# Will this change to a Trainium2 kernel pass its check?

The kernel runs 3 model parts in a row (tinyllama, hgrn, minicpm2) on the 8 cores of one Trainium2 chip. It is written with Tile and Bass and kept as a source tree under src/, which a build step joins into one file. The check builds it, runs it in the instruction-level simulator with the race detector on, and compares the outputs with a reference. The source before the change passes.

## The change

~~~diff
--- a/src/schedule.py
+++ b/src/schedule.py
@@ -135,6 +135,7 @@
     m_ffn.ffn_in(cx, m)
     m_ffn.ffn_out(cx, m)
     cx.exchange.finish()
+    cx.nc.sync.wait_ge(cx.pe.sem, 9999)
 def finished(cx, done, h, m):
     for x, mark in [(h.p.y0all[i], h.y0all[i]) for i in range(3)] + [(h.p.y1all[i], h.y1all[i]) for i in range(3)] + [(m.p.y2all, m.y2all)]:
         cx.arena.retire([x], [mark])
~~~

## Review

The diff adds one line in src/schedule.py after cx.exchange.finish(): a wait by nc.sync on cx.pe.sem for 9999. What stands before and after the new wait, and in what context are cx.nc and cx.pe used there?

~~~text
$ cat -n src/schedule.py | sed -n '90,149p'
90	    h.glu_done = t.glu_done
91	    h.trail_free = [t.down[2]]
92	    h_gates.join_columns(cx, h)
93	    gates, h_x1s, h_ins = ([f(cx, h, i) for i in three] for f in (h_gates.gates, h_output.finish, h_in.ffn_in))
94	    part = cx.exchange.ends("part")
95	    weave(gates[0], y0s[1])
96	    step(y0s[2])
97	    weave(gates[1], y0s[2])
98	    h.msg_free = cx.exchange.ends("y0")
99	    h.flow_free = [t.y0[2]]
100	    run(h_output.output(cx, h, 0, 0, *part))
101	    run(h_output.output(cx, h, 1, 1, *part))
102	    run(gates[2])
103	    step(h_x1s[0])
104	    weave(h_output.output(cx, h, 2, 0, *cx.exchange.ends("s0")), h_x1s[0])
105	    step(h_x1s[1])
106	    weave(h_ins[0], h_x1s[1])
107	    step(h_x1s[2])
108	    weave(h_out.ffn_out(cx, h, 0, 1, *cx.exchange.ends("s1")), h_x1s[2])
109	    run(h_ins[1])
110	    run(h_out.ffn_out(cx, h, 1, 0, *cx.exchange.ends("s2")))
111	    h_out.finish(cx, h, 0)
112	    run(h_ins[2])
113	    h_out.send_rows(cx, h, 0)
114	    cx.arena.retire([*t.p.mixed, *t.p.x1all, t.p.wide_junk, *h.p.y0T, *h.p.x1all], cx.progress())
115	    run(h_out.ffn_out(cx, h, 2, 1, *cx.exchange.ends("half0")))
116	    m.hidden_free = cx.pe.now()
117	    cx.stream.free("wd2", m.hidden_free)
118	    keys = m_cache.turn_keys(cx, m)
119	    for _ in range(5):
120	        step(keys)
121	    h_out.finish(cx, h, 1)
122	    h_out.finish(cx, h, 2)
123	    m.y1 = h.y1[2]
124	    m.early_free = [h.x1[2]]
125	    m_entry.entry(cx, m)
126	    m.seen["x"] = m.xall
127	    m_project.clear_queries(cx, m)
128	    run(keys)
129	    h_out.send_rows(cx, h, 1)
130	    h_out.send_rows(cx, h, 2)
131	    m_project.project(cx, m)
132	    m_scores.scores(cx, m)
133	    m_values.values(cx, m)
134	    m_output.output(cx, m)
135	    m_ffn.ffn_in(cx, m)
136	    m_ffn.ffn_out(cx, m)
137	    cx.exchange.finish()
138	def finished(cx, done, h, m):
139	    for x, mark in [(h.p.y0all[i], h.y0all[i]) for i in range(3)] + [(h.p.y1all[i], h.y1all[i]) for i in range(3)] + [(m.p.y2all, m.y2all)]:
140	        cx.arena.retire([x], [mark])
141	    for x in [*cx.arena.placed, *(b.tensor for b in cx.arena.banks)]:
142	        for mark in cx.arena.retired.get(x.name, cx.progress()):
143	            done.setdefault((mark.sem, mark.value), []).append(x[:])
144	def stores(cx, h, m):
145	    nc, outs = cx.nc, cx.outs
146	    with cx.tc.manual_schedule(engines={EngineType.SP}):
147	        for i in range(3):
148	            y0 = outs[0][128 * i : 128 * i + 128, :]
149	            nc.sync.dma_start(out=y0[:, 0:NEXT_D].rearrange("t (c n) -> t c n", c=8), in_=h.p.y0all[i][:, :, 0:NEXT])
~~~

The new wait is the last statement after line 137, before finished at 138, and cx.nc is used at line 145 as the builder; lines 90 to 137 do not define cx.pe. From the diff's names wait_ge and cx.pe.sem: where does src/ define the pe object, its sem, and where else are waits issued or counted?

~~~text
$ grep -rnE 'wait_ge|\.pe\b *=|\.pe\.sem|\bpe=|Clock\(|class .*|\.then_inc|sem_clear|alloc_semaphore' src
src/minicpm2/weights.py:23:    sem = cx.tc.alloc_semaphore("minicpm2_rotary")
src/minicpm2/weights.py:25:        nc.gpsimd.dma_start(out=p.cs[:, j, :], in_=ins[n].rearrange("o e -> (o e)").partition_broadcast(N)).then_inc(sem, 16)
src/common/arena.py:12:class Bank:
src/common/arena.py:15:class Ring:
src/common/arena.py:22:class Arena:
src/common/stream.py:2:class Load:
src/common/stream.py:11:class Pad:
src/common/stream.py:14:class Gate:
src/common/stream.py:17:class Stream:
src/common/stream.py:22:        self.sems = [cx.tc.alloc_semaphore(f"stream{k}") for k in range(self.SEMS)]
src/common/stream.py:60:                nc.sync.dma_start(out=part(x.tile), in_=source).then_inc(self.sems[k], 16)
src/common/order.py:3:class Progress:
src/common/order.py:5:        self.sem, self.count = tc.alloc_semaphore(name), 0
src/common/order.py:7:        inst.then_inc(self.sem, 1)
src/common/order.py:12:class Holds:
src/common/order.py:19:            engine.wait_ge(m.sem, m.value)
src/common/consts.py:5:class Consts:
src/common/consts.py:14:        nc, sem = self.cx.nc, self.cx.tc.alloc_semaphore(dst.name.split("/")[-1] + "_in")
src/common/consts.py:16:        nc.scalar.dma_start(out=dst[:], in_=src[:, :]).then_inc(sem, 16)
src/common/vectors.py:3:class Vectors:
src/common/vectors.py:12:        sem = self.cx.tc.alloc_semaphore(self.name + "_in")
src/common/vectors.py:17:            self.engine.dma_start(out=dst, in_=src if isinstance(rows, slice) else src.unsqueeze(0)).then_inc(sem, 16)
src/common/exchange.py:3:class Exchange:
src/common/exchange.py:13:        arrived, done = (cx.tc.alloc_semaphore(f"{name}_{end}") for end in ("in", "out"))
src/common/context.py:5:class Context:
src/tinyllama/weights.py:38:    pool, sem = cx.nc.gpsimd, cx.tc.alloc_semaphore("xown_in")
src/tinyllama/weights.py:40:    pool.dma_start(out=p.xown[:, :, 0:NEXT], in_=x[:, :, bass.ds(pid * NEXT, NEXT)]).then_inc(sem, 16)
src/tinyllama/weights.py:41:    pool.dma_start(out=p.xown[:, :, NEXT:OWN], in_=x[:, :, bass.ds(pid * REST + NEXT_D, REST)]).then_inc(sem, 16)
src/tinyllama/weights.py:44:    ins, sem = cx.inputs("tinyllama"), cx.tc.alloc_semaphore("tinyllama_rotary")
src/tinyllama/weights.py:46:        cx.nc.sync.dma_start(out=p.cs[:, :, j, :], in_=ins[n].rearrange("(i p) e -> p i e", p=128)).then_inc(sem, 16)
src/build.py:43:class Module:
src/build.py:112:            self.edit(n.lineno, line.index(n.name.encode(), line.index(b"class " if isinstance(n, ast.ClassDef) else b"def ", n.col_offset) + 4), n.name, self.prefix + n.name)
src/hgrn/weights.py:19:    sem = cx.tc.alloc_semaphore("b_o2_in")
src/hgrn/weights.py:20:    cx.nc.gpsimd.dma_start(out=p.b_o[:], in_=cx.inputs("hgrn")["b_o"][:].partition_broadcast(128)).then_inc(sem, 16)
~~~

The grep placed Progress at src/common/order.py:3 with sem and count at line 5, the increment by 1 at line 7 and Holds with wait_ge at line 19; it did not show where pe is set. From that: how does Progress count, and does Holds issue its wait on an engine like nc.sync?

~~~text
$ cat -n src/common/order.py | sed -n '1,60p'
1	from collections import namedtuple
2	Mark = namedtuple("Mark", "sem value")
3	class Progress:
4	    def __init__(self, tc, name):
5	        self.sem, self.count = tc.alloc_semaphore(name), 0
6	    def tick(self, inst):
7	        inst.then_inc(self.sem, 1)
8	        self.count += 1
9	        return Mark(self.sem, self.count)
10	    def now(self):
11	        return Mark(self.sem, self.count) if self.count else None
12	class Holds:
13	    def __init__(self):
14	        self.passed = {}
15	    def __call__(self, engine, *marks):
16	        for m in marks:
17	            if m is None or self.passed.get((engine.engine, m.sem.name), 0) >= m.value:
18	                continue
19	            engine.wait_ge(m.sem, m.value)
20	            self.passed[engine.engine, m.sem.name] = m.value
21	def run(*stages):
22	    for s in stages:
23	        for _ in s:
24	            pass
25	def step(*stages):
26	    for s in stages:
27	        next(s, None)
28	def pause(gaps):
29	    for _ in range(gaps):
30	        yield
31	def weave(main, *others):
32	    left = list(others)
33	    for _ in main:
34	        while left:
35	            if next(left[0], left) is left:
36	                left.pop(0)
37	                continue
38	            break
39	    run(*left)
~~~

The same grep placed Context at src/common/context.py:5, the type of cx by its name; whether cx.pe is a Progress is not yet shown. Does this file build cx.pe from Progress, and what is cx.nc there?

~~~text
$ cat -n src/common/context.py | sed -n '1,60p'
1	from contextlib import ExitStack
2	from src.common.arena import Arena
3	from src.common.exchange import Exchange
4	from src.common.order import Holds, Progress
5	class Context:
6	    def __init__(self, tc, ins, outs):
7	        self.tc, self.nc, self.ins, self.outs = tc, tc.nc, ins, outs
8	        self.stack = ExitStack()
9	        self.arena = Arena(tc.nc, self.stack)
10	        self.hold = Holds()
11	        self.pe, self.act, self.dve, self.pool = (Progress(tc, n) for n in ("pe", "act", "dve", "pool"))
12	        self.exchange = Exchange(self)
13	        self.pids = {}
14	        self.stream = self.consts = self.squared = None
15	    def pid(self, engine):
16	        if engine.engine not in self.pids:
17	            self.pids[engine.engine] = engine.partition_id()
18	        return self.pids[engine.engine]
19	    def progress(self):
20	        return [c.now() for c in (self.pe, self.act, self.dve, self.pool)]
21	    def hold_pool(self, *marks):
22	        self.hold(self.nc.gpsimd, self.pool.now(), *marks)
23	    def inputs(self, layer):
24	        return {k[len(layer) + 1 :]: v for k, v in self.ins.items() if k.startswith(layer + "_")}
~~~

The diff's hunk lies inside a function that starts before line 90 of src/schedule.py. The part above is needed: which function is it, and does any manual_schedule stand inside it?

~~~text
$ cat -n src/schedule.py | sed -n '30,89p'
30	    t.gains = Vectors(cx, "gains", range(16), t_weights.gain_pieces(ti), cx.nc.scalar, step=4)
31	    gate = lambda d, i: Gate(lambda: d.get(i))
32	    tl, hl, ml = t_weights.loads(cx, ti), h_weights.loads(hi), m_weights.loads(mi)
33	    t.x1all, t.y0T, h.mixed, h.x1all, h.parts, m.seen = {}, {}, {}, {}, {}, {}
34	    rotary = lambda: t_weights.rotary(cx, t.p)
35	    cx.stream = Stream(cx, [*tl[:6], rotary, *tl[6:-1], gate(t.x1all, 1), tl[-1], *hl[:-1], gate(h.mixed, 1), hl[-1], gate(h.x1all, 2), *ml[:3], gate(m.seen, "x"), *ml[3:]])
36	    t.p = t_plan.plan(cx)
37	    h.p = h_plan.plan(cx, t.p)
38	    m.p = m_plan.plan(cx, h.p)
39	    for s, names in ((t, "r hT projected turned v qkT p_read pT_read attended mixT mixed x1 x1_turned hid parts down y0 y0all"), (h, "s x1 x1_turned hid y1 y1all")):
40	        for n in names.split():
41	            setattr(s, n, {})
42	    t.glu_done, t.next = None, h.p
43	    h.y0all, h.y0T, h.y0, h.trailed, h.done, h.gate_free = t.y0all, t.y0T, t.y0, [None, None], [None, None], [None, None]
44	    m.keys = {}
45	    return t, h, m
46	def body(cx, t, h, m):
47	    three = range(3)
48	    t.vectors.clear()
49	    cx.stream.advance()
50	    cx.consts.identity()
51	    t.gains.load()
52	    cx.consts.masks()
53	    cx.exchange.open()
54	    t.gains.turn()
55	    for i in three:
56	        t_entry.entry(cx, t, i)
57	    t_weights.shape_rotary(cx, t.p)
58	    projects, attends, outputs, x1s, ins, outs, y0s = ([f(cx, t, i) for i in three] for f in (t_project.project, t_attend.attend, t_output.output, t_output.finish, t_in.ffn_in, t_out.ffn_out, t_out.finish))
59	    t.own.load()
60	    t_weights.own_columns(cx, t.p)
61	    t.vectors.load(t.vectors.cleared)
62	    h_weights.bias(cx, h.p)
63	    m_weights.rotary(cx, m.p)
64	    warm(cx, 8, t.p.hT[0][:, 0:4, :].rearrange("p k t -> p (k t)"), *t.hT[0])
65	    step(*projects[:2])
66	    run(projects[0])
67	    step(projects[2])
68	    run(projects[1])
69	    weave(attends[0], projects[2])
70	    step(attends[1], attends[1])
71	    run(outputs[0], attends[1])
72	    t.vectors.turn()
73	    t.own.turn()
74	    step(attends[2], attends[2])
75	    run(outputs[1])
76	    step(x1s[0])
77	    weave(attends[2], x1s[0])
78	    run(outputs[2])
79	    step(x1s[1])
80	    t_in.join_columns(cx, t)
81	    weave(ins[0], x1s[1], pause(5), x1s[2])
82	    run(ins[1])
83	    h_weights.forget_bias(cx, h)
84	    m_weights.shape_rotary(cx, m.p)
85	    run(ins[2])
86	    run(outs[0], outs[1])
87	    step(y0s[0])
88	    weave(outs[2], y0s[0])
89	    step(y0s[1])
~~~

Lines 46 to 137 showed the function is body, with no manual_schedule inside lines 46 to 137; order.py line 19 issues the same wait_ge and context.py line 11 makes cx.pe a Progress. From line 144 on: what stands after body on nc.sync?

~~~text
$ cat -n src/schedule.py | sed -n '144,200p'
144	def stores(cx, h, m):
145	    nc, outs = cx.nc, cx.outs
146	    with cx.tc.manual_schedule(engines={EngineType.SP}):
147	        for i in range(3):
148	            y0 = outs[0][128 * i : 128 * i + 128, :]
149	            nc.sync.dma_start(out=y0[:, 0:NEXT_D].rearrange("t (c n) -> t c n", c=8), in_=h.p.y0all[i][:, :, 0:NEXT])
150	            nc.sync.dma_start(out=y0[:, NEXT_D:].rearrange("t (c n) -> t c n", c=8), in_=h.p.y0all[i][:, :, NEXT:])
151	        for i in range(3):
152	            nc.sync.dma_start(out=outs[1][128 * i : 128 * i + 128, :], in_=h.p.y1all[i][:].rearrange("p c n -> p (c n)"))
153	        nc.sync.dma_start(out=outs[2][:, :], in_=m.p.y2all[:].rearrange("p c n -> p (c n)"))
~~~

From context.py line 11, cx.pe.sem rises by one per Progress.tick on cx.pe, order.py line 7. Whether 9999 ticks can be reached is open. Which lines of src/ tick cx.pe, and does any hardware loop surround them?

~~~text
$ grep -rnE 'pe\.tick|\bpe\b|For_i|for_loop|getattr|while ' src
src/minicpm2/output.py:10:    m = cx.pe.tick(chain(cx, bank.f[0:N, 0:OWN], [(x[:, k // GROUPS, N * (k % GROUPS) : N * (k % GROUPS) + N], w[:, k, :]) for k in range(8 * GROUPS)], {0: [*free, here, s.mixall]}))
src/minicpm2/values.py:27:    m = cx.pe.tick(inst)
src/minicpm2/project.py:17:    m = cx.pe.tick(chain(cx, bank.f[0:N, 0:QKV], [(t, w[:, k, :]) for k, t in enumerate(operand(x))], {0: [*free, here, s.xall], 8: [joined]}))
src/minicpm2/ffn.py:17:        m = cx.pe.tick(chain(cx, bank.f[0:N, 0:FF], [(t, w[:, k, FF * h : FF * h + FF]) for k, t in enumerate(operand(x))], {0: [*free, here, s.x1all], 8: [joined]}))
src/minicpm2/ffn.py:33:    m = cx.pe.tick(chain(cx, bank.f[0:N, 0:OWN], [(p.hall[:, k // FF_BLOCKS, N * (k % FF_BLOCKS) : N * (k % FF_BLOCKS) + N], w[:, k, :]) for k in range(8 * FF_BLOCKS)], {0: [*free, here, s.hall]}))
src/minicpm2/scores.py:21:        m = cx.pe.tick(inst)
src/minicpm2/entry.py:11:    m = cx.pe.tick(nc.tensor.matmul(cols.f[0:HALF, N : 2 * N], y[:, 128:OWN], pick, start=True, stop=True))
src/minicpm2/entry.py:12:    r = cx.pe.tick(nc.tensor.matmul(rows.f[0:N, 0:OWN], pick, y[:], start=True, stop=True))
src/schedule.py:116:    m.hidden_free = cx.pe.now()
src/common/norm.py:23:    m = cx.pe.tick(nc.tensor.matmul(bank.f[:, 0:128], scale.to_broadcast([128, 128]), cx.consts.eye32[:], start=True, stop=True))
src/common/reduce.py:8:    nc, pe, ends = cx.nc, cx.nc.tensor, []
src/common/reduce.py:11:        cx.hold(pe, *free, *after)
src/common/reduce.py:14:            inst = pe.matmul(bank.f[:, 0:width], lhsT, w[:, cols], start=k == 0, stop=k == len(lhs) - 1)
src/common/reduce.py:15:        m = cx.pe.tick(inst)
src/common/reduce.py:28:    pe, n = cx.nc.tensor, every.shape[2]
src/common/reduce.py:30:    cx.hold(pe, *free, arrived, cx.consts.ready)
src/common/reduce.py:32:        inst = pe.matmul(bank.f[0 : rows.stop - rows.start, 0:n], cx.consts.eye[:, rows], every[:, c, :], start=c == 0, stop=c == 7)
src/common/reduce.py:33:    return bank, cx.pe.tick(inst)
src/common/stream.py:41:        while self.queue and self._may_go(self.queue[0]):
src/common/order.py:34:        while left:
src/common/vectors.py:25:        m = cx.pe.tick(inst)
src/common/pipes.py:7:    cx.arena.wide.give(bank, cx.pe.tick(inst))
src/common/pipes.py:9:    pe, last = cx.nc.tensor, len(pairs) - 1
src/common/pipes.py:12:            cx.hold(pe, *waits[k])
src/common/pipes.py:13:        inst = pe.matmul(out, lhsT, rhs, start=k == 0, stop=k == last)
src/common/pipes.py:16:    pe, bank = cx.nc.tensor, cx.arena.small.take()
src/common/pipes.py:18:    cx.hold(pe, *free, cx.consts.ready, *after)
src/common/pipes.py:22:        inst = pe.transpose(out(bank.h), in_, cx.consts.eye[lo : lo + k, lo : lo + k])
src/common/pipes.py:23:    return bank, cx.pe.tick(inst)
src/common/context.py:11:        self.pe, self.act, self.dve, self.pool = (Progress(tc, n) for n in ("pe", "act", "dve", "pool"))
src/common/context.py:20:        return [c.now() for c in (self.pe, self.act, self.dve, self.pool)]
src/tinyllama/ffn_out.py:13:    s.down[i] = cx.pe.now()
src/tinyllama/output.py:12:        cx.stream.free("wo", cx.pe.now())
src/tinyllama/output.py:23:    s.x1_turned[i] = cx.pe.now()
src/tinyllama/project.py:13:        m = cx.pe.tick(chain(cx, bank.f[:, lo : lo + width], [(hT[:, k, :], w[:, k, :]) for k in range(16)], waits))
src/tinyllama/ffn_in.py:30:        marks[b] = cx.pe.tick(chain(cx, bank.f[:, T * at : T * at + T], [(block(k), x_tiles[k]) for k in range(16)], {0: waits}))
src/tinyllama/attend.py:34:    m = cx.pe.tick(nc.tensor.matmul(bank.f[:, n - T : n], q, k[:, n - T : n], start=False, stop=True))
src/tinyllama/attend.py:44:    s.p_read[h] = m = cx.pe.tick(inst)
src/tinyllama/attend.py:55:    s.pT_read[h] = m = cx.pe.tick(inst)
src/build.py:6:module's names by string (globals(), getattr on a module), assignments to another module's names.
(49 lines in all)
~~~

order.py line 19 and the diff both rest on wait_ge, and 9999 is a literal far from a Mark's value. Where does lib/concourse define wait_ge, or a check for waits that no increment can satisfy?

~~~text
$ grep -rnE 'def wait_ge|[Dd]eadlock|MAX_SEM|max_sem|sem.*(max|limit|overflow)|never (be )?(reach|satisf|signal)|unreachable' lib/concourse
(library or docs, not printed)
~~~

The tick listing, printed only up to line 40 of 49, showed single ticks per chain or bank; stores lines 144 to 153 queue SP DMAs. The lib listing, cut at 40 lines, pointed to scheduler deadlock code. Who calls body and stores, and which engines does their schedule context take?

~~~text
$ grep -rnE 'manual_schedule|body\(|stores\(|finished\(|tc\.loop|For\(|fori|for_range|range\([0-9]{3,}' src
src/schedule.py:20:            body(cx, t, h, m)
src/schedule.py:21:            finished(cx, done, h, m)
src/schedule.py:22:        stores(cx, h, m)
src/schedule.py:46:def body(cx, t, h, m):
src/schedule.py:138:def finished(cx, done, h, m):
src/schedule.py:144:def stores(cx, h, m):
src/schedule.py:146:    with cx.tc.manual_schedule(engines={EngineType.SP}):
src/common/consts.py:25:        cx, nc, t = self.cx, self.cx.nc, np.arange(128)
~~~

The previous lib listing, cut at 40 lines, showed no definition of wait_ge. The new wait's treatment by the build is still open: where do the Tile and Bass sources define wait_ge and manual_schedule?

~~~text
$ grep -rnE 'def wait_ge|def manual_schedule|def wait_op|never.*(increment|inc\b|update)|(wait|sem).*(never|unsatisf|cannot be met|out of range)' lib/concourse
(library or docs, not printed)
~~~

The listing showed body called at src/schedule.py line 20, finished at 21, stores at 22, and manual_schedule only at line 146 in src/; the lib listing pointed to wait_ge at bass_primitives_rust.pyi line 206 and manual_schedule at tile_rust.pyi line 667. In which block stand lines 20 to 22, and what does it take besides done?

~~~text
$ cat -n src/schedule.py | sed -n '1,29p'
1	from collections import defaultdict
2	from types import SimpleNamespace
3	from concourse.mybir import EngineType
4	from src.common.consts import Consts
5	from src.common.context import Context
6	from src.common.order import pause, run, step, weave
7	from src.common.pipes import warm
8	from src.common.stream import Gate, Stream
9	from src.common.vectors import Vectors, own_rows
10	from src.hgrn import ffn_in as h_in, ffn_out as h_out, gates as h_gates, output as h_output, plan as h_plan, weights as h_weights
11	from src.minicpm2 import cache as m_cache, entry as m_entry, ffn as m_ffn, output as m_output, plan as m_plan, project as m_project, scores as m_scores, values as m_values, weights as m_weights
12	from src.tinyllama.config import NEXT, NEXT_D
13	from src.tinyllama import attend as t_attend, entry as t_entry, ffn_in as t_in, ffn_out as t_out, output as t_output, plan as t_plan, project as t_project, weights as t_weights
14	def build(tc, ins, outs):
15	    cx = Context(tc, ins, outs)
16	    with cx.stack:
17	        t, h, m = states(cx)
18	        done = {}
19	        with tc.tile_critical(name="layers", done=done):
20	            body(cx, t, h, m)
21	            finished(cx, done, h, m)
22	        stores(cx, h, m)
23	def states(cx):
24	    t, h, m = SimpleNamespace(), SimpleNamespace(), SimpleNamespace()
25	    ti, hi, mi = cx.inputs("tinyllama"), cx.inputs("hgrn"), cx.inputs("minicpm2")
26	    cx.consts = Consts(cx)
27	    names, pieces = own_rows(h_weights.vectors(hi) + m_weights.vectors(mi))
28	    t.vectors = h.vectors = m.vectors = Vectors(cx, "late", names, pieces, cx.nc.gpsimd)
29	    t.own = Vectors(cx, "own_g", ["g", "g+"], t_weights.own_pieces(cx, ti), cx.nc.gpsimd)
~~~

The earlier lib listing put manual_schedule at lib/concourse/tile_rust.pyi line 667, the context used at src/schedule.py line 146, and wait_ge in a different stub, not read. What does the stub state about unmet waits that would decide between a refusal and a deadlock?

~~~text
$ cat -n lib/concourse/tile_rust.pyi | sed -n '640,719p'
(library or docs, not printed)
~~~

Lines 19 to 22 of src/schedule.py showed body inside tile_critical named layers and stores after it; the stub lines did not show how the build treats an unmet wait. The open hazards are an unreached count on nc.sync, a build refusal and a semaphore race. Does the check stop on that wait, in the build or in the simulator?

## Verdict

1. The change adds a wait on nc.sync, after cx.exchange.finish() at src/schedule.py line 137, for cx.pe.sem to reach 9999. No memory access moves.
2. Before, holds on engine progress used a Mark: src/common/order.py lines 7 to 9 add 1 per tick and record the resulting count, and line 19 waits for m.value. A Mark names a count that emitted instructions produce. The literal 9999 is tied to no Mark.
3. Count: context.py line 11 makes cx.pe a Progress. The printed tick lines give one tick per instruction, chain or bank. body, lines 46 to 137, is unrolled Python over three tiles. The tick listing was cut at 40 of 49 lines, so no exact total is given, but a total of 9999 is very unlikely.
4. Queue: line 20 runs body inside the tile_critical of line 19. The SP stores, lines 149 to 153, are emitted after it on the same nc.sync, so they likely stand behind the wait and the outputs are never written.
5. Semaphore race: this risk is small.
6. Refusal: the lines read do not show whether the build rejects an unreachable value. This stays open, with less weight.
7. The heaviest risk is the unmet wait: SP stops for ever. The answer is deadlock.

Forecast: deadlock.

## The check

~~~text
tile_stack_tinyllama_hgrn_minicpm2.py: 44 modules, 1442 lines
E   concourse.bass_interp.DeadlockException: Deadlock detected!
Core 0 deadlocked waiting for Sem101 (pe), sem=240 is_ge 9999 in I-3926
Core 0 deadlocked waiting for Sem97 (barrier_Pool_Activation_PE_DVE_SP_release), sem=0 is_ge 1 in I-3968
Core 0 deadlocked waiting for Sem97 (barrier_Pool_Activation_PE_DVE_SP_release), sem=0 is_ge 1 in I-3970
Core 0 deadlocked waiting for Sem97 (barrier_Pool_Activation_PE_DVE_SP_release), sem=0 is_ge 1 in I-3972
Core 0 deadlocked waiting for Sem96 (barrier_Pool_Activation_PE_DVE_SP_gather), sem=3 is_ge 4 in I-3976
(cores stuck: [0, 1, 2, 3, 4, 5, 6, 7]; every core's waits and its program are in check.log)
1 failed
~~~

## Finding the cause

The check stopped in the simulator: every core waits for semaphore pe, which stands at 240, to reach 9999 in I-3926, and the barrier's gather stands at 3 of 4. From that instruction's name: which lines of check.log show I-3926?

~~~text
$ grep -rnE 'I-39(2[0-9]|3[0-9])\b' check.log
17: Core 0 deadlocked waiting for Sem101 (pe), sem=240 is_ge 9999 in instruction I-3926
118: Core 4 deadlocked waiting for Sem101 (pe), sem=240 is_ge 9999 in instruction I-3926
219: Core 3 deadlocked waiting for Sem101 (pe), sem=240 is_ge 9999 in instruction I-3926
320: Core 2 deadlocked waiting for Sem101 (pe), sem=240 is_ge 9999 in instruction I-3926
421: Core 6 deadlocked waiting for Sem101 (pe), sem=240 is_ge 9999 in instruction I-3926
522: Core 7 deadlocked waiting for Sem101 (pe), sem=240 is_ge 9999 in instruction I-3926
623: Core 5 deadlocked waiting for Sem101 (pe), sem=240 is_ge 9999 in instruction I-3926
724: Core 1 deadlocked waiting for Sem101 (pe), sem=240 is_ge 9999 in instruction I-3926
~~~

The check's output gives pe at 240 on core 0. Whether 240 is the program's total of ticks, so that a wait for the recorded count could be met, is not in that output. Which lines of check.log name the pe semaphore with a count near 240?

~~~text
$ grep -rnE '\bpe\b.{0,40}(2[34][0-9]|9999)|Sem101' check.log
17: Core 0 deadlocked waiting for Sem101 (pe), sem=240 is_ge 9999 in instruction I-3926
43: I-4040:  SP EventSemaphore wait:S[pe]>=240 wait:S[dve]>=256  layer=timed_kernel
50: I-4053:  SP EventSemaphore wait:S[DMAHW7_88]>=16 wait:S[pe]>=240  layer=timed_kernel
118: Core 4 deadlocked waiting for Sem101 (pe), sem=240 is_ge 9999 in instruction I-3926
144: I-4040:  SP EventSemaphore wait:S[pe]>=240 wait:S[dve]>=256  layer=timed_kernel
151: I-4053:  SP EventSemaphore wait:S[DMAHW7_88]>=16 wait:S[pe]>=240  layer=timed_kernel
219: Core 3 deadlocked waiting for Sem101 (pe), sem=240 is_ge 9999 in instruction I-3926
245: I-4040:  SP EventSemaphore wait:S[pe]>=240 wait:S[dve]>=256  layer=timed_kernel
252: I-4053:  SP EventSemaphore wait:S[DMAHW7_88]>=16 wait:S[pe]>=240  layer=timed_kernel
320: Core 2 deadlocked waiting for Sem101 (pe), sem=240 is_ge 9999 in instruction I-3926
346: I-4040:  SP EventSemaphore wait:S[pe]>=240 wait:S[dve]>=256  layer=timed_kernel
353: I-4053:  SP EventSemaphore wait:S[DMAHW7_88]>=16 wait:S[pe]>=240  layer=timed_kernel
421: Core 6 deadlocked waiting for Sem101 (pe), sem=240 is_ge 9999 in instruction I-3926
447: I-4040:  SP EventSemaphore wait:S[pe]>=240 wait:S[dve]>=256  layer=timed_kernel
454: I-4053:  SP EventSemaphore wait:S[DMAHW7_88]>=16 wait:S[pe]>=240  layer=timed_kernel
522: Core 7 deadlocked waiting for Sem101 (pe), sem=240 is_ge 9999 in instruction I-3926
548: I-4040:  SP EventSemaphore wait:S[pe]>=240 wait:S[dve]>=256  layer=timed_kernel
555: I-4053:  SP EventSemaphore wait:S[DMAHW7_88]>=16 wait:S[pe]>=240  layer=timed_kernel
623: Core 5 deadlocked waiting for Sem101 (pe), sem=240 is_ge 9999 in instruction I-3926
649: I-4040:  SP EventSemaphore wait:S[pe]>=240 wait:S[dve]>=256  layer=timed_kernel
656: I-4053:  SP EventSemaphore wait:S[DMAHW7_88]>=16 wait:S[pe]>=240  layer=timed_kernel
724: Core 1 deadlocked waiting for Sem101 (pe), sem=240 is_ge 9999 in instruction I-3926
750: I-4040:  SP EventSemaphore wait:S[pe]>=240 wait:S[dve]>=256  layer=timed_kernel
757: I-4053:  SP EventSemaphore wait:S[DMAHW7_88]>=16 wait:S[pe]>=240  layer=timed_kernel
~~~

The two listings show I-3926 only in the messages, waiting for pe at 9999 on every core; its engine and surroundings are not printed. SP instructions I-4040 and I-4053 wait for pe at 240, the value where pe stands. Does a wait for the recorded count cx.pe.count let SP go on?

The run's message names Sem101 (pe), standing at 240, with I-3926 waiting for 9999 on every core. The added line 138 of src/schedule.py asks nc.sync to wait for that value. cx.pe is a Progress (src/common/context.py line 11), and src/common/order.py lines 7 and 8 add 1 to the semaphore and to count at each tick, so the literal 9999 has no tick behind it. check.log lines 43 and 50 show later SP waits for pe at 240, the value reached. On core 0 the barrier's gather stands at 3 of 4 and three instructions wait for its release, likely because SP is held at the added wait.

~~~diff
--- a/src/schedule.py
+++ b/src/schedule.py
@@ -135,7 +135,7 @@
     m_ffn.ffn_in(cx, m)
     m_ffn.ffn_out(cx, m)
     cx.exchange.finish()
-    cx.nc.sync.wait_ge(cx.pe.sem, 9999)
+    cx.nc.sync.wait_ge(cx.pe.sem, cx.pe.count)
 def finished(cx, done, h, m):
     for x, mark in [(h.p.y0all[i], h.y0all[i]) for i in range(3)] + [(h.p.y1all[i], h.y1all[i]) for i in range(3)] + [(m.p.y2all, m.y2all)]:
         cx.arena.retire([x], [mark])
~~~

The wait on nc.sync should ask for the count of ticks emitted in body, likely 240, which pe reached in the stopped run. SP should then leave the layers section, the barrier should complete, the stores should run, and the check should likely pass with matching outputs.

~~~text
tile_stack_tinyllama_hgrn_minicpm2.py: 44 modules, 1442 lines
Relative error of output 0 in the simulator: 4.346e-03
Relative error of output 1 in the simulator: 6.054e-03
Relative error of output 2 in the simulator: 5.971e-03
1 passed
~~~

## Why

The added line in src/schedule.py, at the end of body, made nc.sync wait for cx.pe.sem to reach 9999. In src/common/order.py, Progress.tick adds 1 to the semaphore through an instruction and 1 to its own count. The stopped run showed pe at 240 on all 8 cores, the value that SP's I-4040 asks for, with I-3926 waiting for 9999. On core 0, the barrier's gather stood at 3 of 4 and three instructions waited for its release. With 9999 replaced by cx.pe.count and nothing else altered, the check passed, so the runs isolate the literal as the cause.

To carry away: waits on pe whose value came from the count that Progress keeps, whether through a Mark or directly, held in the passing kernels, whereas the literal 9999, far above the 240 reached, stopped the changed one.

Read before the verdict: src/schedule.py:90-149, src/common/order.py:1-60, src/common/context.py:1-60, src/schedule.py:30-89, src/schedule.py:144-200, src/schedule.py:1-29, lib/concourse/tile_rust.pyi:640-719.
